# Will this change to a Trainium2 kernel pass its check?

The kernel runs 3 model parts in a row (ditl, mixerb, mamba370) on the 8 cores of one Trainium2 chip. It is written with Tile and Bass and kept as a source tree under src/, which a build step joins into one file. The check builds it, runs it in the instruction-level simulator with the race detector on, and compares the outputs with a reference. The source before the change passes.

## The change

~~~diff
--- a/src/common/stream.py
+++ b/src/common/stream.py
@@ -4,10 +4,10 @@
     def __init__(self, tc):
         self.tc, self.nc, self.turn, self.ids = tc, tc.nc, 0, {}
         self.ring = [tc.alloc_semaphore(f"stream{i}") for i in range(RING)]
-    def pid(self, queue):
-        if queue not in self.ids:
-            self.ids[queue] = queue.partition_id()
-        return self.ids[queue]
+    def pid(self, engine):
+        if engine not in self.ids:
+            self.ids[engine] = engine.partition_id()
+        return self.ids[engine]
     def burst(self, loads, queue=None, hold=None):
         queue, done, plan = queue or self.nc.sync, {}, []
         for tile, pieces in loads:
--- a/src/common/warm.py
+++ b/src/common/warm.py
@@ -1,9 +1,9 @@
-from src.common.types import P
 BANK = 7
-def fill(ctx, count, cols=512):
+def fill(ctx, count, after=None, cols=512):
     if not count:
         return
-    bank = ctx.bank(BANK, name="warm")
+    bank, ones = ctx.bank(BANK, name="warm"), ctx.sb("c.ones")
     for i in range(count):
-        ctx.nc.tensor.matmul(bank[:, 0:cols], ctx.sb("c.ident")[:], ctx.sb("c.ones")[:, 0:cols], start=True, stop=True)
+        rhs = ones[:, 0:cols] if after is None or i else after
+        ctx.nc.tensor.matmul(bank[:, 0 : rhs.shape[1]], ctx.sb("c.ident")[:], rhs, start=True, stop=True)
 
--- a/src/ditl/loads.py
+++ b/src/ditl/loads.py
@@ -12,7 +12,6 @@
         tile(2),
         tile(3),
     ])
-    ctx.stream.pid(ctx.nc.sync)
     rows = sb("d.vec.rows")
     burst([(rows, [
         (rows[0:1, :], ctx.row("ditl_b_q")),
@@ -21,6 +20,7 @@
         (rows[10:58, :], ctx.rows("ditl_b_mod")),
     ])])
     burst([(sb("d.w" + n), [(sb("d.w" + n)[:], ctx.tiles(ins["ditl_w_" + n][:, :]))]) for n in ("q", "k", "v")])
+    ctx.stream.pid(ctx.nc.sync)
     bmod = ins["ditl_b_mod"][:].rearrange("(o v p) -> o v p", o=1, p=1024)
     burst([
         (sb("d.bv"), [(sb("d.bv")[:], ctx.row("ditl_b_v"))]),
@@ -29,16 +29,11 @@
     ])
 def proj(ctx):
     ins, sb = ctx.ins, ctx.sb
-    own = ins["ditl_x"][:, :].rearrange("(a r) (b j n) -> a r j b n", a=4, j=2, n=128)
+    own = ins["ditl_x"][:, :].rearrange("(a r) d -> a r d", a=4)
     pid = ctx.stream.pid(ctx.nc.sync)
-    tile, pieces = sb("d.xown"), []
-    for j in range(2):
-        for a in range(4):
-            at = 64 * j + 16 * a
-            pieces.append((tile[at : at + 16, :].rearrange("p (b n) -> p b n", n=128), own[a, bass.ds(pid * 16, 16), j]))
     ctx.stream.burst([
         (sb("d.wo"), [(sb("d.wo")[:], ctx.tiles(ins["ditl_w_o"][:, :]))]),
-        (tile, pieces),
+        (sb("d.rows"), [(sb("d.rows")[:], own[:, bass.ds(pid * 16, 16), :])]),
         (sb("d.bo"), [(sb("d.bo")[:], ctx.row("ditl_b_o"))]),
         (sb("d.bdn"), [(sb("d.bdn")[:], ctx.row("ditl_b_down"))]),
     ])
--- a/src/ditl/norm_mid.py
+++ b/src/ditl/norm_mid.py
@@ -5,7 +5,7 @@
     x1, mv, mod, n2T = sb("d.x1"), sb("d.mv2"), sb("d.mod34"), sb("d.n2T")
     norm.row_stats(nc, mv, sb("d.st2"), [x1[:, 0:256], x1[:, 256:512]])
     mean, rstd = norm.join_halves(ctx, mv, 3)
-    warm.fill(ctx, 8)
+    warm.fill(ctx, 6)
     nc.vector.tensor_scalar(sb("d.n2")[:], x1[:], mean, rstd, OP.subtract, OP.mult)
     for half in range(2):
         bank = ctx.bank(4 + half, (P, 2, P), BF16, "n2T")
--- a/src/ditl/plan.py
+++ b/src/ditl/plan.py
@@ -11,8 +11,8 @@
         r("d.wmod01", (P, 4, 512), BF16, "start", "start"),
         r("d.wmod25", (P, 8, 512), BF16, "start", "d.attn"),
         r("d.modrow", (P, 3, 512), BF16, "start", "d.attn"),
-        r("d.modg", (8, 6144), BF16, "start", "d.attn"),
-        r("d.bmod", (1, 2, 1024), BF16, "start", "d.attn"),
+        r("d.modg", (8, 6144), BF16, "start", "d.ffn"),
+        r("d.bmod", (1, 2, 1024), BF16, "start", "d.ffn"),
         r("d.mod01", (P, 16), F32, "d.norm", "d.norm"),
         r("d.mod34", (P, 16), F32, "d.attn", "d.proj"),
         r("d.mod2", (P, 512), F32, "d.attn", "d.proj"),
@@ -30,17 +30,18 @@
         r("d.mv", (P, 4, 2), F32, "start", "d.norm"),
         r("d.rs", (P, 2, 4), F32, "start", "d.norm"),
         r("d.hT", (P, 8, 512), BF16, "d.norm", "d.qkv"),
-        r("d.qT", (P, 512), BF16, "d.qkv", "d.attn"),
+        r("d.qT", (P, 2, 512), BF16, "start", "d.attn"),
         r("d.kT", (P, 512), BF16, "d.qkv", "d.attn"),
         r("d.v", (P, 4, 2, 65), BF16, "d.qkv", "d.attn"),
         r("d.nmax", (P, 8), F32, "d.attn", "d.attn"),
-        r("d.dmax", (P, 8, P), BF16, "d.attn", "d.attn"),
+        r("d.dmax", (P, 2, 4, P), BF16, "d.attn", "d.attn"),
         r("d.pT", (P, 8, 512), BF16, "d.attn", "d.attn"),
         r("d.recip", (P, 2, 4), F32, "d.attn", "d.attn"),
         r("d.mixn", (P, 4, P), BF16, "d.attn", "d.attn"),
         r("d.mixT", (P, 512), BF16, "d.attn", "d.attn"),
         r("d.mixG", (P, 8, 64), BF16, "start", "d.proj"),
-        r("d.xown", (P, 512), BF16, "start", "d.proj"),
+        r("d.rows", (64, 1024), BF16, "start", "d.attn"),
+        r("d.xown", (P, 512), F32, "d.attn", "d.proj"),
         r("d.x1", (P, 512), F32, "d.proj", "d.out"),
         r("d.st2", (P, 2, 6), F32, "d.proj", "d.proj"),
         r("d.mv2", (P, 4), F32, "d.proj", "d.proj"),
--- a/src/ditl/proj.py
+++ b/src/ditl/proj.py
@@ -1,4 +1,10 @@
 from src.common.types import OP
+def own_rows(ctx, bank):
+    nc, sb = ctx.nc, ctx.sb
+    b, rows = ctx.bank(bank, name="own"), sb("d.rows")[:].rearrange("t (b j n) -> t j b n", j=2, n=128)
+    for j in range(2):
+        nc.tensor.matmul(b[64 * j : 64 * j + 64, :], sb("c.ident")[0:64, 0:64], rows[:, j], start=True, stop=True)
+    nc.scalar.copy(sb("d.xown")[:], b[:])
 def project(ctx):
     nc, sb = ctx.nc, ctx.sb
     x1, first = sb("d.x1"), None
--- a/src/ditl/qkv.py
+++ b/src/ditl/qkv.py
@@ -3,6 +3,8 @@
     def __init__(self, ctx):
         self.ctx = ctx
         self.q, self.k, self.v = ctx.bank(0, name="q"), ctx.bank(1, name="k"), ctx.bank(2, (P, 4, P), F32, "v")
+        ctx.nc.gpsimd.memset(ctx.sb("d.qT")[64:P, 0], 0.0)
+        ctx.nc.gpsimd.memset(ctx.sb("d.qT")[0:64, 1], 0.0)
         bias = ctx.sb("d.bv")[:].unsqueeze(1).to_broadcast([1, 4, P])
         ctx.nc.tensor.matmul(self.v[:], ctx.sb("c.ones")[0:1, 0:P], bias, start=True, stop=False)
     def add(self, i):
@@ -16,7 +18,9 @@
         nc, sb = self.ctx.nc, self.ctx.sb
         vec = sb("d.vec.cols")
         nc.gpsimd.memset(sb("d.v")[:, :, :, 64:65], 1.0)
-        nc.vector.tensor_scalar(sb("d.qT")[:], self.q[:], vec[:, 0:1], 0.125, OP.add, OP.mult)
         nc.scalar.activation(sb("d.kT")[:], self.k[:], ACT.Identity, bias=vec[:, 1:2])
+        for h in range(2):
+            e = slice(64 * h, 64 * h + 64)
+            nc.vector.tensor_scalar(sb("d.qT")[e, h], self.q[e, :], vec[e, 0:1], 0.125, OP.add, OP.mult)
         nc.scalar.copy(sb("d.v")[:, :, :, 0:64], self.v[:].rearrange("p m (h e) -> p m h e", h=2))
 
--- a/src/ditl/scores.py
+++ b/src/ditl/scores.py
@@ -1,26 +1,24 @@
+from src.common import warm
 from src.common.types import ACT, AX, OP, P
 S_BANKS = ((3, 4, 5, 6), (0, 1, 2, 3))
 T_BANKS = ((4, 5, 6, 0), (1, 2, 3, 4))
-def maxima(ctx, h):
+def maxima(ctx, h, fill):
     nc, sb = ctx.nc, ctx.sb
-    e = slice(64 * h, 64 * h + 64)
     for m in range(4):
-        at = 4 * h + m
         bank = ctx.bank(S_BANKS[h][m], name="s")
-        nc.tensor.matmul(bank[:], sb("d.qT")[e, 128 * m : 128 * m + 128], sb("d.kT")[e, :], start=True, stop=True)
-        nc.vector.tensor_reduce(sb("d.nmax")[:, at : at + 1], bank[:], AX.X, OP.max, negate=True)
-        nmax = sb("d.nmax")[:, at : at + 1]
+        nc.tensor.matmul(bank[:], sb("d.qT")[:, h, 128 * m : 128 * m + 128], sb("d.kT")[:], start=True, stop=True)
+        warm.fill(ctx, fill)
+        nmax = sb("d.nmax")[:, 4 * h + m : 4 * h + m + 1]
+        nc.vector.tensor_reduce(nmax, bank[:], AX.X, OP.max, negate=True)
         if h == 0:
-            nc.scalar.activation(sb("d.dmax")[:, at], sb("c.ident")[:], ACT.Copy, scale=nmax)
+            nc.scalar.activation(sb("d.dmax")[:, h, m], sb("c.ident")[:], ACT.Copy, scale=nmax)
         else:
-            nc.gpsimd.tensor_single_scalar(sb("d.dmax")[:, at], sb("c.ident")[:], nmax, OP.mult)
+            nc.gpsimd.tensor_single_scalar(sb("d.dmax")[:, h, m], sb("c.ident")[:], nmax, OP.mult)
 def exponentials(ctx, h):
     nc, sb = ctx.nc, ctx.sb
-    e = slice(64 * h, 64 * h + 64)
     for n in range(4):
         bank = ctx.bank(T_BANKS[h][n], name="sT")
-        nc.tensor.matmul(bank[:], sb("d.kT")[e, 128 * n : 128 * n + 128], sb("d.qT")[e, :], start=True, stop=False)
-        for m in range(4):
-            nc.tensor.matmul(bank[:, 128 * m : 128 * m + 128], sb("c.ones")[:, 0:P], sb("d.dmax")[:, 4 * h + m], start=False, stop=m == 3)
+        nc.tensor.matmul(bank[:], sb("d.kT")[:, 128 * n : 128 * n + 128], sb("d.qT")[:, h], start=True, stop=False)
+        nc.tensor.matmul(bank[:], sb("c.ones")[:, 0:P], sb("d.dmax")[:, h].rearrange("p m t -> p (m t)"), start=False, stop=True)
         nc.scalar.activation(sb("d.pT")[:, 4 * h + n], bank[:], ACT.Exp)
 
--- a/src/mamba370/loads.py
+++ b/src/mamba370/loads.py
@@ -10,7 +10,7 @@
         pieces.append((rows[8 + 4 * f : 12 + 4 * f, :], taps[:, 2048 + 128 * f : 2176 + 128 * f]))
     cols = [(sb("s.hcolb")[:, i : i + 1], ins["mamba370_" + n][:].rearrange("(p o) -> p o", o=1)) for i, n in enumerate(("dt_bias", "a_log"))]
     ctx.stream.burst([(rows, pieces), (sb("s.skip4"), [(sb("s.skip4")[:], ctx.row("mamba370_skip"))]), (sb("s.hcolb"), cols)])
-def weights(ctx):
+def weights(ctx, hold):
     ins, sb, w = ctx.ins, ctx.sb, ctx.sb("s.w")
     pid = ctx.stream.pid(ctx.nc.sync)
     ctx.stream.burst([
@@ -21,5 +21,5 @@
             (w[:, :, GATE:DT], ctx.tiles(ins["mamba370_w_z"][:, :])),
         ]),
         (sb("s.wo"), [(sb("s.wo")[:], ctx.tiles(ins["mamba370_w_o"][:, :]))]),
-    ])
+    ], hold=hold)
 
--- a/src/mamba370/plan.py
+++ b/src/mamba370/plan.py
@@ -4,24 +4,24 @@
 EARLY, SINCE = "start", "m.tok0"
 def regions():
     r = Region
-    return vectors.regions("s.vec", 26, EARLY, "d.proj", "m.tok1") + [
-        r("s.w", (P, 8, 776), BF16, SINCE, "s.proj"),
+    return vectors.regions("s.vec", 26, EARLY, "d.out", "s.proj") + [
+        r("s.w", (P, 8, 776), BF16, SINCE, "s.scan"),
         r("s.wo", (P, 2, 1024), BF16, SINCE, "s.out"),
-        r("s.skip4", (1, 4), BF16, EARLY, "d.proj"),
-        r("s.skiprow", (1, 256), BF16, EARLY, "d.proj"),
+        r("s.skip4", (1, 4), BF16, EARLY, "d.out"),
+        r("s.skiprow", (1, 256), BF16, EARLY, "d.out"),
         r("s.skip", (P, 2), F32, EARLY, "s.scan"),
-        r("s.hcolb", (4, 2), BF16, EARLY, "d.proj"),
+        r("s.hcolb", (4, 2), BF16, EARLY, "d.out"),
         r("s.hcol", (4, 4), F32, EARLY, "s.scan"),
-        r("s.diag", (P, 16, P), BF16, EARLY, "s.proj"),
+        r("s.diag", (P, 16, P), BF16, EARLY, "s.scan"),
         r("s.neg", (P, P), BF16, EARLY, "s.scan"),
         r("s.eye", (4, 8), F32, EARLY, "s.scan"),
         r("s.ones4", (4, 256), F32, EARLY, "s.scan"),
         r("s.st", (P, 8), F32, "s.proj", "s.out"),
-        r("s.sq", (P, 512), F32, "s.proj", "s.proj"),
-        r("s.n", (P, 384), BF16, "s.proj", "s.proj"),
-        r("s.nT", (P, 6, 32), BF16, "s.proj", "s.proj"),
-        r("s.nG", (P, 8, 6, 32), BF16, "start", "s.proj"),
-        r("s.u", (P, 4, 260), BF16, EARLY, "s.proj"),
+        r("s.sq", (P, 512), F32, "s.proj", "s.scan"),
+        r("s.n", (P, 384), BF16, "s.proj", "s.scan"),
+        r("s.nT", (P, 6, 32), BF16, "s.proj", "s.scan"),
+        r("s.nG", (P, 8, 6, 32), BF16, "start", "s.scan"),
+        r("s.u", (P, 4, 260), BF16, EARLY, "s.scan"),
         r("s.th", (P, 6, 256), BF16, "s.proj", "s.scan"),
         r("s.uT", (P, 4, 256), BF16, "s.proj", "s.scan"),
         r("s.gate", (P, 2, 256), BF16, "s.proj", "s.scan"),
--- a/src/mamba370/proj.py
+++ b/src/mamba370/proj.py
@@ -1,43 +1,26 @@
 from src.common.types import ACT, F32, OP, P
-from src.mamba370.config import DT, GATE
-U_BANKS, CONV_BANKS, Z_BANKS = (1, 2), (3, 4), (5, 6)
+from src.mamba370.config import GATE
+U_BANKS, CONV_BANKS, Z_BANK = {2: 1, 3: 2, 0: 3, 1: 1}, {2: 4, 3: 5, 0: 4, 1: 5}, 6
 def moving(ctx, k):
     return ctx.sb("s.nG")[:, :, k, :].rearrange("p r (a i) -> p a r i", a=2)
 def multiply(ctx, out, at, width):
     for k in range(6):
         ctx.nc.tensor.matmul(out, ctx.sb("s.w")[:, k, at : at + width], moving(ctx, k), start=k == 0, stop=k == 5)
-def conv(ctx, i, f):
-    nc, sb = ctx.nc, ctx.sb
-    u, th = sb("s.u"), sb("s.th")
-    bank = ctx.bank(U_BANKS[i % 2], (P, 256), F32, "u")
+def features(ctx, f):
+    bank = ctx.bank(U_BANKS[f], (P, 256), F32, "u")
     multiply(ctx, bank[:], 128 * f, 128)
-    nc.vector.tensor_copy(u[:, f, 4:260], bank[:])
-    bank = ctx.bank(CONV_BANKS[i % 2], (P, 256), F32, "conv")
+    ctx.nc.vector.tensor_copy(ctx.sb("s.u")[:, f, 4:260], bank[:])
+def conv(ctx, f):
+    nc, u, th = ctx.nc, ctx.sb("s.u"), ctx.sb("s.th")
+    bank = ctx.bank(CONV_BANKS[f], (P, 256), F32, "conv")
     for j in range(4):
-        nc.tensor.matmul(bank[:], sb("s.diag")[:, 4 * f + j], u[:, f, 1 + j : 257 + j], start=j == 0, stop=j == 3)
+        nc.tensor.matmul(bank[:], ctx.sb("s.diag")[:, 4 * f + j], u[:, f, 1 + j : 257 + j], start=j == 0, stop=j == 3)
     nc.scalar.activation(th[:, f], bank[:], ACT.Tanh)
-    nc.vector.scalar_tensor_tensor(sb("s.uT")[:, f], th[:, f], 1.0, bank[:], OP.add, OP.mult)
+    nc.vector.scalar_tensor_tensor(ctx.sb("s.uT")[:, f], th[:, f], 1.0, bank[:], OP.add, OP.mult)
 def gate(ctx, f):
-    nc, sb = ctx.nc, ctx.sb
-    bank = ctx.bank(Z_BANKS[f], (P, 256), F32, "z")
+    nc, th = ctx.nc, ctx.sb("s.th")
+    bank = ctx.bank(Z_BANK, (P, 256), F32, "z")
     multiply(ctx, bank[:], GATE + 128 * f, 128)
-    nc.scalar.activation(sb("s.th")[:, 4 + f], bank[:], ACT.Tanh, scale=0.5)
-    nc.vector.scalar_tensor_tensor(sb("s.gate")[:, f], sb("s.th")[:, 4 + f], 1.0, bank[:], OP.add, OP.mult)
-def steps(ctx):
-    nc, sb = ctx.nc, ctx.sb
-    dt, t, hcol, run = sb("s.dtT"), sb("s.tmp"), sb("s.hcol"), sb("s.runT")
-    bank = ctx.bank(0, (4, 256), F32, "dt")
-    multiply(ctx, bank[:], DT, 4)
-    nc.scalar.activation(t[:, 0], bank[:], ACT.Abs, bias=hcol[:, 0:1])
-    nc.vector.tensor_scalar(t[:, 3], bank[:], hcol[:, 0:1], 0.0, OP.add, OP.max)
-    nc.scalar.activation(t[:, 1], t[:, 0], ACT.Exp, scale=-1.0)
-    nc.scalar.activation(t[:, 2], t[:, 1], ACT.Ln, bias=1.0)
-    nc.vector.tensor_tensor(dt[:], t[:, 3], t[:, 2], OP.add)
-    nc.vector.tensor_single_scalar(t[:, 0], dt[:], hcol[:, 2:3], OP.mult)
-    nc.vector.tensor_tensor_scan(run[:], sb("s.ones4")[:], t[:, 0], 0.0, OP.mult, OP.add)
-    bank = ctx.bank(0, (P, 2, 8), F32, "col")
-    for a in range(2):
-        for i, src in enumerate((dt, run)):
-            nc.tensor.matmul(bank[:, a, 4 * i : 4 * i + 4], src[:, 128 * a : 128 * a + 128], sb("s.eye")[:, 4:8], start=True, stop=True)
-    nc.vector.tensor_copy(sb("s.col")[:], bank[:])
+    nc.scalar.activation(th[:, 4 + f], bank[:], ACT.Tanh, scale=0.5)
+    nc.vector.scalar_tensor_tensor(ctx.sb("s.gate")[:, f], th[:, 4 + f], 1.0, bank[:], OP.add, OP.mult)
 
--- a/src/mamba370/scan.py
+++ b/src/mamba370/scan.py
@@ -1,13 +1,12 @@
 from src.common.types import ACT, BF16, F32, OP, P
-RUN_BANKS, LINK_BANK, V_BANK, MIX_BANKS = (0, 1), 2, 3, (5, 6)
+RUN_BANKS, LINK_BANK, V_BANK, MIX_BANKS = (0, 2), 3, 4, (5, 6)
 def fade(ctx, h):
     nc, sb = ctx.nc, ctx.sb
     run, col, neg = sb("s.runT"), sb("s.col"), sb("s.neg")
     bank = ctx.bank(RUN_BANKS[h % 2], (P, 384), F32, "runb")
     minus = sb("s.eye")[:, h : h + 1].to_broadcast([4, P])
-    nc.tensor.matmul(bank[:, 0:128], minus, run[:, 0:128], start=True, stop=False)
+    nc.tensor.matmul(bank[:, 0:256], minus, run[:], start=True, stop=False)
     nc.tensor.matmul(bank[:, 0:128], sb("c.ident")[:], neg[:], start=False, stop=True)
-    nc.tensor.matmul(bank[:, 128:256], minus, run[:, 128:256], start=True, stop=True)
     nc.tensor.matmul(bank[:, 256:384], minus, run[:, 128:256], start=True, stop=False)
     nc.tensor.matmul(bank[:, 256:384], sb("c.ident")[:], neg[:], start=False, stop=True)
     for a, at in ((0, slice(0, 256)), (1, slice(256, 384))):
@@ -27,19 +26,19 @@
             nc.tensor.transpose(bank[:, a, 128 * f : 128 * f + 128], sb("s.uT")[:, f, 128 * a : 128 * a + 128], sb("c.ident")[:])
     split = lambda ap: ap.rearrange("p t (h e) -> p t h e", e=64)
     nc.vector.tensor_tensor(split(sb("s.vd")[:]), split(bank[:]), sb("s.col")[:, :, 0:4].unsqueeze(3).to_broadcast([P, 2, 4, 64]), OP.mult)
-def mix(ctx):
+def weigh(ctx, h):
+    fade = ctx.sb("s.fade")[:, h]
+    ctx.nc.vector.tensor_tensor(fade, fade, ctx.sb("s.link")[:], OP.mult)
+def mix(ctx, f):
     nc, sb = ctx.nc, ctx.sb
     fades, vd = sb("s.fade"), sb("s.vd")
-    for f in range(2):
-        bank = ctx.bank(MIX_BANKS[f], (P, 256), F32, "mix")
-        for q in range(2):
-            h, e = 2 * f + q, slice(64 * q, 64 * q + 64)
-            nc.vector.tensor_tensor(fades[:, h], fades[:, h], sb("s.link")[:], OP.mult)
-            src = slice(64 * h, 64 * h + 64)
-            nc.tensor.matmul(bank[e, 0:128], vd[:, 0, src], fades[:, h, 0:128], start=True, stop=True)
-            nc.tensor.matmul(bank[e, 128:256], vd[:, 0, src], fades[:, h, 128:256], start=True, stop=False)
-            nc.tensor.matmul(bank[e, 128:256], vd[:, 1, src], fades[:, h, 256:384], start=False, stop=True)
-        nc.vector.scalar_tensor_tensor(sb("s.mix")[:, f], sb("s.uT")[:, f], sb("s.skip")[:, f : f + 1], bank[:], OP.mult, OP.add)
-        nc.vector.scalar_tensor_tensor(sb("s.gm")[:, f], sb("s.gate")[:, f], 0.5, sb("s.mix")[:, f], OP.mult, OP.mult)
-        nc.scalar.activation(sb("s.gm2")[:, f], sb("s.gm")[:, f], ACT.Square)
+    bank = ctx.bank(MIX_BANKS[f], (P, 256), F32, "mix")
+    for q in range(2):
+        h, e = 2 * f + q, slice(64 * q, 64 * q + 64)
+        src = slice(64 * h, 64 * h + 64)
+        nc.tensor.matmul(bank[e, :], vd[:, 0, src], fades[:, h, 0:256], start=True, stop=False)
+        nc.tensor.matmul(bank[e, 128:256], vd[:, 1, src], fades[:, h, 256:384], start=False, stop=True)
+    nc.vector.scalar_tensor_tensor(sb("s.mix")[:, f], sb("s.uT")[:, f], sb("s.skip")[:, f : f + 1], bank[:], OP.mult, OP.add)
+    nc.vector.scalar_tensor_tensor(sb("s.gm")[:, f], sb("s.gate")[:, f], 0.5, sb("s.mix")[:, f], OP.mult, OP.mult)
+    nc.scalar.activation(sb("s.gm2")[:, f], sb("s.gm")[:, f], ACT.Square)
 
--- /dev/null
+++ b/src/mamba370/steps.py
@@ -0,0 +1,27 @@
+from src.common.types import ACT, F32, OP, P
+from src.mamba370.config import DT
+from src.mamba370.proj import multiply
+BANK = 0
+def start(ctx):
+    nc, sb = ctx.nc, ctx.sb
+    t, hcol = sb("s.tmp"), sb("s.hcol")
+    bank = ctx.bank(BANK, (4, 256), F32, "dt")
+    multiply(ctx, bank[:], DT, 4)
+    nc.scalar.activation(t[:, 0], bank[:], ACT.Abs, bias=hcol[:, 0:1])
+    nc.scalar.activation(t[:, 1], t[:, 0], ACT.Exp, scale=-1.0)
+    nc.scalar.activation(t[:, 2], t[:, 1], ACT.Ln, bias=1.0)
+    nc.vector.tensor_scalar(t[:, 3], bank[:], hcol[:, 0:1], 0.0, OP.add, OP.max)
+def run(ctx):
+    nc, sb = ctx.nc, ctx.sb
+    dt, t = sb("s.dtT"), sb("s.tmp")
+    nc.vector.tensor_tensor(dt[:], t[:, 3], t[:, 2], OP.add)
+    nc.vector.tensor_single_scalar(t[:, 0], dt[:], sb("s.hcol")[:, 2:3], OP.mult)
+    nc.vector.tensor_tensor_scan(sb("s.runT")[:], sb("s.ones4")[:], t[:, 0], 0.0, OP.mult, OP.add)
+def columns(ctx):
+    nc, sb = ctx.nc, ctx.sb
+    bank = ctx.bank(BANK, (P, 2, 8), F32, "col")
+    for a in range(2):
+        for i, src in enumerate((sb("s.dtT"), sb("s.runT"))):
+            nc.tensor.matmul(bank[:, a, 4 * i : 4 * i + 4], src[:, 128 * a : 128 * a + 128], sb("s.eye")[:, 4:8], start=True, stop=True)
+    nc.vector.tensor_copy(sb("s.col")[:], bank[:])
+
--- a/src/mixerb/plan.py
+++ b/src/mixerb/plan.py
@@ -3,7 +3,7 @@
 from src.common.types import BF16, F32, P
 from src.mixerb.config import BLOCKS, COLS
 SMALL, SINCE = "start", "d.ffn"
-DOWN_SINCE = {0: "d.ffn", 1: "m.tok0"}
+DOWN_SINCE = {0: "d.ffn", 1: "d.ffn"}
 def regions():
     r = Region
     out = [
@@ -12,7 +12,7 @@
     ]
     for n in BLOCKS:
         tok, ch = f"m.tok{n}", f"m.ch{n}"
-        out += vectors.regions(f"m.vec{n}", 21, SMALL, "d.proj", ch)
+        out += vectors.regions(f"m.vec{n}", 21, SMALL, "m.tok0", ch)
         out += [
             r(f"m.g{n}", (P, COLS), BF16, SMALL, tok),
             r(f"m.b{n}", (P, COLS), BF16, SMALL, tok),
--- a/src/mixerb/prep.py
+++ b/src/mixerb/prep.py
@@ -5,10 +5,9 @@
     nc, shift = ctx.nc, ctx.sb("m.shift")
     nc.vector.memset(shift[:], 0.0)
     nc.vector.tensor_copy(shift[:, 1], ctx.sb("c.ident")[:])
-    pid = ctx.stream.pid(nc.sync)
+    pid = ctx.stream.pid(nc.vector)
     flat = lambda t: t[:].rearrange("p a q -> p (a q)")
-    sel = ctx.sb("m.sel")
-    ctx.stream.burst([(sel, [(flat(sel), flat(shift)[:, bass.ds((pid < 4) * 128, 256)])])])
+    nc.vector.tensor_copy(flat(ctx.sb("m.sel")), flat(shift)[:, bass.ds((pid < 4) * 128, 256)])
 def turn(ctx, n, bank):
     vectors.columns(ctx, f"m.vec{n}", bank)
     ctx.nc.vector.tensor_copy(ctx.sb(f"m.bc{n}")[:], ctx.sb(f"m.vec{n}.cols")[:, 9:15])
--- a/src/schedule.py
+++ b/src/schedule.py
@@ -4,7 +4,7 @@
 from src.common.types import ACT, ENG
 from src.ditl import attend, config as ditl_config, down, loads as ditl_loads, mod, norm_in, norm_mid, out as ditl_out, plan as ditl_plan, proj, qkv, scores, up
 from src.mamba370 import config as mamba_config, loads as mamba_loads, norm_in as mamba_norm, out as mamba_out, plan as mamba_plan
-from src.mamba370 import prep as mamba_prep, proj as mamba_proj, scan
+from src.mamba370 import prep as mamba_prep, proj as mamba_proj, scan, steps
 from src.mixerb import channel, config as mixer_config, gather, loads as mixer_loads, out as mixer_out, plan as mixer_plan, prep as mixer_prep, token
 STAGES = ["start", "d.norm", "d.qkv", "d.attn", "d.proj", "d.ffn", "d.out", "m.tok0", "m.ch0", "m.tok1", "m.ch1", "s.proj", "s.scan", "s.out"]
 def shard_spec():
@@ -24,6 +24,7 @@
         ctx.exchange.close()
 def ditl_start(ctx):
     nc, sb, ex = ctx.nc, ctx.sb, ctx.exchange
+    ctx.stream.pid(nc.vector)
     ditl_loads.first(ctx)
     nc.scalar.preload_act_table(ACT.Exp)
     consts.build(ctx)
@@ -33,18 +34,17 @@
     mod.partial(ctx, 0, 0, nc.scalar.copy)
     ex.arrive(mod.gather(ctx, 0), [sb("d.modg")])
     ditl_loads.proj(ctx)
-    mixer_prep.select(ctx)
-    ditl_loads.up(ctx)
     for n in range(2):
         mixer_loads.small(ctx, n)
     mamba_loads.small(ctx)
-    warm.fill(ctx, 14)
+    ditl_loads.up(ctx)
+    warm.fill(ctx, 16)
     norm_in.stats(ctx)
     norm_in.normalize(ctx)
     vectors.columns(ctx, "d.vec", 2)
     mod.bias(ctx)
     mod.columns(ctx, 1, sb("d.mod01"), 0)
-    warm.fill(ctx, 6)
+    warm.fill(ctx, 4)
     project = qkv.Project(ctx)
     for k in range(8):
         norm_in.transpose(ctx, k)
@@ -55,12 +55,13 @@
     project.finish()
 def ditl_attention(ctx):
     nc, sb, ex = ctx.nc, ctx.sb, ctx.exchange
-    scores.maxima(ctx, 0)
+    warm.fill(ctx, 3)
+    scores.maxima(ctx, 0, 0)
     ex.open([sb("d.modg")])
     mod.partial(ctx, 1, 5, nc.scalar.copy)
     mod.partial(ctx, 2, 6, nc.scalar.copy)
     ex.arrive(mod.gather(ctx, 1) + mod.gather(ctx, 2), [sb("d.modg")])
-    scores.maxima(ctx, 1)
+    scores.maxima(ctx, 1, 1)
     scores.exponentials(ctx, 0)
     scores.exponentials(ctx, 1)
     ex.open([sb("d.mixG")])
@@ -68,61 +69,66 @@
     attend.values(ctx, 1)
     attend.turn(ctx)
     attend.send(ctx)
+    mixer_prep.select(ctx)
     mod.state_rows(ctx, 5, sb("d.mod2"))
     mod.columns(ctx, 6, sb("d.mod34"), 3072)
-    mod.all_rows(ctx, (3, 4), sb("d.mod5"))
-    mamba_prep.heads(ctx, 6)
-    for n in range(2):
-        mixer_prep.turn(ctx, n, 6)
-    nc.scalar.preload_act_table(ACT.Gelu_apprx_tanh)
-    warm.fill(ctx, 4)
+    proj.own_rows(ctx, 3)
+    warm.fill(ctx, 5, sb("d.mixT")[:])
 def ditl_feed_forward(ctx):
-    sb, ex = ctx.sb, ctx.exchange
+    nc, sb, ex = ctx.nc, ctx.sb, ctx.exchange
     ditl_loads.down(ctx, proj.project(ctx))
     norm_mid.normalize(ctx)
     ex.open([sb("d.h2G")])
     norm_mid.send(ctx)
-    warm.fill(ctx, 22)
+    warm.fill(ctx, 1, sb("d.n2S")[:, 7].rearrange("p k t -> p (k t)"))
+    mod.all_rows(ctx, (3, 4), sb("d.mod5"))
+    mamba_prep.heads(ctx, 6)
+    nc.scalar.preload_act_table(ACT.Gelu_apprx_tanh)
+    warm.fill(ctx, 12)
     begun = up.up(ctx)
     ditl_out.fold(ctx)
     mamba_prep.taps(ctx)
     mixer_loads.up(ctx, 0, begun)
     mixer_loads.down(ctx, 0)
     mixer_loads.up(ctx, 1)
+    mixer_loads.down(ctx, 1)
     ex.open([sb("d.partG")])
     down.down(ctx)
+    mixer_prep.turn(ctx, 0, 6)
     mixer_prep.fold(ctx, 0, 6)
-    warm.fill(ctx, 10)
-    ex.open([sb("m.xG0"), sb("m.hG0"), sb("d.y0G")], sems=2)
+    warm.fill(ctx, 5)
+    ex.open([sb("m.xG0"), sb("m.hG0"), sb("d.y0G")], sems=3)
     ditl_out.finish(ctx)
 def mixer(ctx):
     sb, ex = ctx.sb, ctx.exchange
     x = xb = sb("d.y0")
     for n in range(2):
-        got = gather.rows(ctx, sb(f"m.xG{n}"), xb)
+        hG, xG, h = sb(f"m.hG{n}"), sb(f"m.xG{n}"), sb(f"m.h{n}")
         gather.normalize(ctx, n, x)
-        got += gather.rows(ctx, sb(f"m.hG{n}"), sb(f"m.h{n}"))
-        ex.arrive(got, [sb(f"m.xG{n}"), sb(f"m.hG{n}")], block=n == 0)
+        warm.fill(ctx, 6)
+        ex.arrive(gather.rows(ctx, hG, h), [hG], block=n == 0)
+        ex.arrive(gather.rows(ctx, xG, xb, sem=1), [xG], sem=1)
         if n == 0:
-            ex.arrive(ditl_out.send(ctx, 1), [sb("d.y0G")], sem=1)
+            ex.arrive(ditl_out.send(ctx, 2), [sb("d.y0G")], sem=2)
+            mixer_prep.turn(ctx, 1, 4)
             mixer_prep.fold(ctx, 1, 4)
         else:
             mamba_prep.weights(ctx)
-        warm.fill(ctx, 18)
+        warm.fill(ctx, 12, h[:])
         begun = token.up(ctx, n)
         banks = token.down(ctx, n)
         channel.normalize(ctx, n, banks)
         if n == 0:
-            mixer_loads.down(ctx, 1, begun)
-            mamba_loads.weights(ctx)
+            mamba_loads.weights(ctx, begun)
+        else:
             ditl_out.store(ctx)
-        warm.fill(ctx, 10)
+        warm.fill(ctx, 8)
         ex.open([sb(f"m.partG{n}")])
         channel.up(ctx, n)
         channel.quarter(ctx, n, banks)
         channel.down(ctx, n)
-        warm.fill(ctx, 14)
-        ex.open([sb("m.xG1"), sb("m.hG1")] if n == 0 else [sb("s.nG"), sb("m.y1G")], sems=1 + n)
+        warm.fill(ctx, 9, sb(f"m.part{n}")[:, 1])
+        ex.open([sb("m.xG1"), sb("m.hG1")] if n == 0 else [sb("s.nG"), sb("m.y1G")], sems=2)
         x = channel.fold(ctx, n)
         xb = sb("m.y1" if n else "m.xb")
         ctx.nc.scalar.copy(xb[:], x[:, 0:384])
@@ -130,21 +136,35 @@
     nc, sb, ex = ctx.nc, ctx.sb, ctx.exchange
     nc.scalar.preload_act_table_set("natural_log_exp_and_others")
     mamba_norm.normalize(ctx)
-    ex.arrive(mamba_norm.send(ctx, 0), [sb("s.nG")])
+    ex.arrive(mamba_norm.send(ctx, 0), [sb("s.nG")], block=True)
     ex.arrive(gather.rows(ctx, sb("m.y1G"), sb("m.y1"), sem=1), [sb("m.y1G")], sem=1)
-    warm.fill(ctx, 14)
-    mamba_proj.steps(ctx)
+    warm.fill(ctx, 14, sb("s.nT")[:].rearrange("p k t -> p (k t)"))
+    steps.start(ctx)
     nc.scalar.preload_act_table(ACT.Exp)
-    for i, f in enumerate((2, 3, 0, 1)):
-        mamba_proj.conv(ctx, i, f)
-    for h in range(2):
-        scan.fade(ctx, h)
-        mamba_proj.gate(ctx, h)
-    for h in range(2, 4):
-        scan.fade(ctx, h)
+    mamba_proj.features(ctx, 2)
+    mamba_proj.features(ctx, 3)
+    steps.run(ctx)
+    mamba_proj.features(ctx, 0)
+    mamba_proj.conv(ctx, 2)
+    mamba_proj.conv(ctx, 3)
+    mamba_proj.features(ctx, 1)
+    mamba_proj.conv(ctx, 0)
+    steps.columns(ctx)
+    scan.fade(ctx, 0)
+    mamba_proj.conv(ctx, 1)
     scan.link(ctx)
+    scan.fade(ctx, 1)
     scan.scaled_values(ctx)
-    scan.mix(ctx)
+    mamba_proj.gate(ctx, 0)
+    scan.weigh(ctx, 0)
+    scan.weigh(ctx, 1)
+    scan.fade(ctx, 2)
+    scan.mix(ctx, 0)
+    mamba_proj.gate(ctx, 1)
+    scan.fade(ctx, 3)
+    scan.weigh(ctx, 2)
+    scan.weigh(ctx, 3)
+    scan.mix(ctx, 1)
     mixer_out.store(ctx)
     ex.open([sb("s.partG")])
     mamba_out.partial(ctx)
~~~

## Review

The diff changes lifetimes in three plan files and the number of semaphores in ex.open, so placement and the exchange decide much. Which lines of src/ define Region, the pool behind ctx.sb, ctx.bank, and the open, arrive and close methods?

~~~text
$ grep -rnE '^class |^    def |^def (fill|regions|place|rows|columns|partial|gather|bias|state_rows|all_rows|send|heads|taps|turn|fold|select|store)|alloc_semaphore|Region\(' src/common
src/common/warm.py:3:def fill(ctx, count, cols=512):
src/common/arena.py:4:class Region:
src/common/arena.py:5:    def __init__(self, name, shape, dtype, first, last):
src/common/arena.py:29:class Arena:
src/common/arena.py:30:    def __init__(self, sbuf, psum, regions, stages):
src/common/arena.py:36:    def __getitem__(self, name):
src/common/arena.py:41:    def bank(self, index, shape=(P, 512), dtype=F32, name="bank"):
src/common/stream.py:3:class Stream:
src/common/stream.py:4:    def __init__(self, tc):
src/common/stream.py:6:        self.ring = [tc.alloc_semaphore(f"stream{i}") for i in range(RING)]
src/common/stream.py:7:    def pid(self, queue):
src/common/stream.py:11:    def burst(self, loads, queue=None, hold=None):
src/common/consts.py:3:def regions(last):
src/common/consts.py:5:        Region("c.ident", (P, P), BF16, "start", last),
src/common/consts.py:6:        Region("c.ones", (P, 512), BF16, "start", last),
src/common/consts.py:7:        Region("c.mhalf", (P, 4), F32, "start", last),
src/common/consts.py:8:        Region("c.quarter", (1, P), BF16, "start", last),
src/common/vectors.py:3:def regions(name, count, first, used, last):
src/common/vectors.py:4:    return [Region(name + ".rows", (count, P), BF16, first, used), Region(name + ".cols", (P, count), F32, first, last)]
src/common/vectors.py:5:def columns(ctx, name, bank):
src/common/fold.py:4:def regions(last):
src/common/fold.py:6:        Region("f.m16", (P, 16), F32, "start", "start"),
src/common/fold.py:7:        Region("f.quad", (P, 2, 64), BF16, "start", last),
src/common/fold.py:8:        Region("f.mix", (P, 64), BF16, "start", last),
src/common/fold.py:9:        Region("f.all", (P, 2, 64), BF16, "start", last),
src/common/fold.py:10:        Region("f.pair", (P, P), F32, "start", last),
src/common/fold.py:11:        Region("f.diff", (P, P), F32, "start", last),
src/common/fold.py:12:        Region("f.one", (1, P), F32, "start", last),
src/common/fold.py:13:        Region("f.eps", (1, 3), F32, "start", last),
src/common/exchange.py:3:class Exchange:
src/common/exchange.py:4:    def __init__(self, tc):
src/common/exchange.py:6:    def open(self, outs, sems=1):
src/common/exchange.py:10:    def close(self):
src/common/exchange.py:14:    def gather(self, dst, src, pattern, sem=0, **sizes):
src/common/exchange.py:16:    def scatter(self, dst, src, pattern, sem=0, **sizes):
src/common/exchange.py:18:    def arrive(self, count, outs, sem=0, block=False):
src/common/context.py:3:class Ctx:
src/common/context.py:4:    def __init__(self, tc, ins, outs, arena):
src/common/context.py:7:    def sb(self, name):
src/common/context.py:9:    def bank(self, *args, **kwargs):
(43 lines in all)
~~~

The result shows that src/common/exchange.py holds open, close, gather, scatter and arrive in about 20 lines. The diff raises sems to 3 in one ex.open and splits arrivals by sem. How many semaphores does open take, who increments each, and what does block order?

~~~text
$ cat -n src/common/exchange.py | sed -n '1,60p'
1	from src.common.types import CORES
2	GROUP = [list(range(CORES))]
3	class Exchange:
4	    def __init__(self, tc):
5	        self.tc, self.block, self.cc = tc, None, None
6	    def open(self, outs, sems=1):
7	        self.close()
8	        self.block = self.tc.collective(replica_groups=GROUP, shared_outs=[o[:] for o in outs], sems=sems)
9	        self.cc = self.block.__enter__()
10	    def close(self):
11	        if self.block:
12	            self.block.__exit__(None, None, None)
13	            self.block = self.cc = None
14	    def gather(self, dst, src, pattern, sem=0, **sizes):
15	        return self.cc.remote_dma_broadcast_einops(dst, src, remote_sem=self.cc.sems[sem], repeat=pattern, sizes=sizes or None)
16	    def scatter(self, dst, src, pattern, sem=0, **sizes):
17	        return self.cc.remote_dma_broadcast_einops(dst, src, remote_sem=self.cc.sems[sem], rearrange=pattern, sizes=sizes or None)
18	    def arrive(self, count, outs, sem=0, block=False):
19	        return self.cc.wait_inc(self.cc.sems[sem], count, acquire=[o[:] for o in outs], block_collective=block)
~~~

In src/common/arena.py lines 4 to 45 hold Region, Arena and bank, which decide where each tile of the changed plans lies. How are offsets chosen from first and last stages?

~~~text
$ cat -n src/common/arena.py | sed -n '1,60p'
1	from src.common.types import F32, P, PSUM, size_of
2	LIMIT = 207 * 1024
3	BANK = 2048
4	class Region:
5	    def __init__(self, name, shape, dtype, first, last):
6	        self.name, self.shape, self.dtype, self.first, self.last = name, list(shape), dtype, first, last
7	        n = size_of(dtype)
8	        for d in shape[1:]:
9	            n *= d
10	        self.bytes = (n + 63) // 64 * 64
11	        self.offset = None
12	def pack(regions, stages):
13	    index = {s: i for i, s in enumerate(stages)}
14	    placed, top = [], 0
15	    for r in sorted(regions, key=lambda r: -r.bytes):
16	        a, b = index[r.first], index[r.last]
17	        assert a <= b, r.name
18	        busy = sorted((q.offset, q.offset + q.bytes) for q in placed if index[q.first] <= b and a <= index[q.last])
19	        at = 0
20	        for lo, hi in busy:
21	            if at + r.bytes <= lo:
22	                break
23	            at = max(at, hi)
24	        r.offset = at
25	        placed.append(r)
26	        top = max(top, at + r.bytes)
27	    assert top <= LIMIT, f"the plan needs {top} bytes of SBUF"
28	    return top
29	class Arena:
30	    def __init__(self, sbuf, psum, regions, stages):
31	        self.sbuf, self.psum = sbuf, psum
32	        self.used = pack(regions, stages)
33	        self.regions = {r.name: r for r in regions}
34	        assert len(self.regions) == len(regions), "two regions with one name"
35	        self.tiles, self.count = {}, 0
36	    def __getitem__(self, name):
37	        if name not in self.tiles:
38	            r = self.regions[name]
39	            self.tiles[name] = self.sbuf.tile(r.shape, r.dtype, name=name.replace(".", "_"), tag=name, offset=r.offset)
40	        return self.tiles[name]
41	    def bank(self, index, shape=(P, 512), dtype=F32, name="bank"):
42	        self.count += 1
43	        tag = f"{name}{self.count}"
44	        return self.psum.tile(list(shape), dtype, name=tag, tag=tag, offset=index * BANK)
45	def open_pools(stack, tc):
46	    sbuf = stack.enter_context(tc.tile_pool(name="arena", bufs=1))
47	    psum = stack.enter_context(tc.tile_pool(name="banks", bufs=1, space=PSUM))
48	    return sbuf, psum
~~~

Exchange passes sems to tc.collective and block to wait_inc; pack can give tiles whose stages do not meet the same bytes, so a use after a region's last stage is the first hazard. Others: ditl_out.store moved to m.tok1, select moved to d.attn, SBUF growth, three semaphores, partial stop flags. Which last stages do the tiles in src/ditl/plan.py carry?

~~~text
$ cat -n src/ditl/plan.py | sed -n '1,75p'
1	from src.common import vectors
2	from src.common.arena import Region
3	from src.common.types import BF16, F32, P
4	def regions():
5	    r = Region
6	    return vectors.regions("d.vec", 58, "start", "d.norm", "d.ffn") + [
7	        *(r(f"d.in{m}", (P, 1024), BF16, "start", "d.norm") for m in range(4)),
8	        r("d.condb", (P, 1), BF16, "start", "start"),
9	        r("d.cond", (P, 2), F32, "start", "start"),
10	        r("d.sc", (P, 32), BF16, "start", "d.attn"),
11	        r("d.wmod01", (P, 4, 512), BF16, "start", "start"),
12	        r("d.wmod25", (P, 8, 512), BF16, "start", "d.attn"),
13	        r("d.modrow", (P, 3, 512), BF16, "start", "d.attn"),
14	        r("d.modg", (8, 6144), BF16, "start", "d.attn"),
15	        r("d.bmod", (1, 2, 1024), BF16, "start", "d.attn"),
16	        r("d.mod01", (P, 16), F32, "d.norm", "d.norm"),
17	        r("d.mod34", (P, 16), F32, "d.attn", "d.proj"),
18	        r("d.mod2", (P, 512), F32, "d.attn", "d.proj"),
19	        r("d.mod5", (P, 1024), BF16, "d.attn", "d.ffn"),
20	        r("d.bv", (1, P), BF16, "start", "d.qkv"),
21	        r("d.bo", (1, 1024), BF16, "start", "d.proj"),
22	        r("d.bdn", (1, 1024), BF16, "start", "d.out"),
23	        r("d.wq", (P, 8, P), BF16, "start", "d.qkv"),
24	        r("d.wk", (P, 8, P), BF16, "start", "d.qkv"),
25	        r("d.wv", (P, 8, P), BF16, "start", "d.qkv"),
26	        r("d.wo", (P, 8, 1024), BF16, "start", "d.proj"),
27	        r("d.wup", (P, 8, 1024), BF16, "start", "d.ffn"),
28	        r("d.wdn", (P, 8, 1024), BF16, "start", "d.ffn"),
29	        r("d.st", (P, 4, 2, 6), F32, "start", "d.norm"),
30	        r("d.mv", (P, 4, 2), F32, "start", "d.norm"),
31	        r("d.rs", (P, 2, 4), F32, "start", "d.norm"),
32	        r("d.hT", (P, 8, 512), BF16, "d.norm", "d.qkv"),
33	        r("d.qT", (P, 512), BF16, "d.qkv", "d.attn"),
34	        r("d.kT", (P, 512), BF16, "d.qkv", "d.attn"),
35	        r("d.v", (P, 4, 2, 65), BF16, "d.qkv", "d.attn"),
36	        r("d.nmax", (P, 8), F32, "d.attn", "d.attn"),
37	        r("d.dmax", (P, 8, P), BF16, "d.attn", "d.attn"),
38	        r("d.pT", (P, 8, 512), BF16, "d.attn", "d.attn"),
39	        r("d.recip", (P, 2, 4), F32, "d.attn", "d.attn"),
40	        r("d.mixn", (P, 4, P), BF16, "d.attn", "d.attn"),
41	        r("d.mixT", (P, 512), BF16, "d.attn", "d.attn"),
42	        r("d.mixG", (P, 8, 64), BF16, "start", "d.proj"),
43	        r("d.xown", (P, 512), BF16, "start", "d.proj"),
44	        r("d.x1", (P, 512), F32, "d.proj", "d.out"),
45	        r("d.st2", (P, 2, 6), F32, "d.proj", "d.proj"),
46	        r("d.mv2", (P, 4), F32, "d.proj", "d.proj"),
47	        r("d.n2", (P, 512), BF16, "d.proj", "d.proj"),
48	        r("d.n2T", (P, 8, 64), BF16, "d.proj", "d.proj"),
49	        r("d.n2S", (P, 8, 8, 32), BF16, "d.proj", "d.ffn"),
50	        r("d.h2G", (P, 8, 8, 32), BF16, "start", "d.ffn"),
51	        r("d.hid", (P, 8, 256), BF16, "d.ffn", "d.ffn"),
52	        r("d.part", (P, 2, 1024), BF16, "d.ffn", "d.out"),
53	        r("d.partG", (P, 2, 1024), BF16, "start", "d.out"),
54	        r("d.y0", (P, 512), BF16, "d.out", "m.tok0"),
55	        r("d.y0G", (P, 4, 2, 512), BF16, "start", "m.ch0"),
56	    ]
~~~

The plan gives d.y0G last stage m.ch0 at line 55, while the diff moves ditl_out.store into the n == 1 branch, stage m.tok1; d.modg and d.bmod now reach d.ffn, as mod.all_rows likely needs. Which tiles in src/mixerb/plan.py begin at m.tok1 or later, and how long do m.shift, m.sel, m.bc and m.part live?

~~~text
$ cat -n src/mixerb/plan.py | sed -n '1,60p'
1	from src.common import vectors
2	from src.common.arena import Region
3	from src.common.types import BF16, F32, P
4	from src.mixerb.config import BLOCKS, COLS
5	SMALL, SINCE = "start", "d.ffn"
6	DOWN_SINCE = {0: "d.ffn", 1: "m.tok0"}
7	def regions():
8	    r = Region
9	    out = [
10	        r("m.shift", (P, 3, P), BF16, "start", "s.out"),
11	        r("m.sel", (P, 2, P), BF16, "start", "m.tok1"),
12	    ]
13	    for n in BLOCKS:
14	        tok, ch = f"m.tok{n}", f"m.ch{n}"
15	        out += vectors.regions(f"m.vec{n}", 21, SMALL, "d.proj", ch)
16	        out += [
17	            r(f"m.g{n}", (P, COLS), BF16, SMALL, tok),
18	            r(f"m.b{n}", (P, COLS), BF16, SMALL, tok),
19	            r(f"m.wtu{n}", (P, 2, 384), BF16, SINCE, tok),
20	            r(f"m.wtd{n}", (P, 3, P), BF16, SINCE, tok),
21	            r(f"m.btd{n}", (1, P), BF16, SMALL, tok),
22	            r(f"m.wup{n}", (P, 6, 768), BF16, SINCE, ch),
23	            r(f"m.wdn{n}", (P, 6, 768), BF16, DOWN_SINCE[n], ch),
24	            r(f"m.bdn{n}", (1, 768), BF16, SMALL, ch),
25	            r(f"m.bc{n}", (P, 6), BF16, SMALL, "m.tok0"),
26	            r(f"m.bup{n}", (P, 6), F32, SINCE, ch),
27	            r(f"m.st{n}", (P, 2, 6), F32, tok, ch),
28	            r(f"m.mv{n}", (P, 4), F32, tok, tok),
29	            r(f"m.mw{n}", (P, 4), F32, tok, ch),
30	            r(f"m.c{n}", (P, COLS), F32, tok, tok),
31	            r(f"m.h{n}", (P, COLS), BF16, tok, tok),
32	            r(f"m.hG{n}", (P, 2, 2, COLS), BF16, "start", tok),
33	            r(f"m.xG{n}", (P, 2, 2, COLS), BF16, "start", tok),
34	            r(f"m.u{n}", (P, 3, 2, COLS), BF16, tok, tok),
35	            r(f"m.h2{n}", (P, 2, COLS), BF16, tok, ch),
36	            r(f"m.hT{n}", (P, 6, P), BF16, ch, ch),
37	            r(f"m.hid{n}", (P, 6, P), BF16, ch, ch),
38	            r(f"m.xq{n}", (P, 2, COLS), F32, ch, ch),
39	            r(f"m.part{n}", (P, 2, COLS), BF16, ch, ch),
40	            r(f"m.partG{n}", (P, 2, COLS), BF16, "start", ch),
41	        ]
42	    return out + [
43	        r("m.xb", (P, COLS), BF16, "m.ch0", "m.tok1"),
44	        r("m.y1", (P, COLS), BF16, "m.ch1", "s.out"),
45	        r("m.y1G", (P, 2, 2, COLS), BF16, "start", "s.scan"),
46	    ]
~~~

m.shift lives to s.out and m.sel to m.tok1, so moving select opens no lifetime hazard; m.c1, m.h1, m.u1 and m.h21 begin at m.tok1 and may share bytes with d.y0G. What are the sizes and stages of the mamba370 tiles, so that pack can be worked through for d.y0G and the SBUF limit?

~~~text
$ cat -n src/mamba370/plan.py | sed -n '1,60p'
1	from src.common import vectors
2	from src.common.arena import Region
3	from src.common.types import BF16, F32, P
4	EARLY, SINCE = "start", "m.tok0"
5	def regions():
6	    r = Region
7	    return vectors.regions("s.vec", 26, EARLY, "d.proj", "m.tok1") + [
8	        r("s.w", (P, 8, 776), BF16, SINCE, "s.proj"),
9	        r("s.wo", (P, 2, 1024), BF16, SINCE, "s.out"),
10	        r("s.skip4", (1, 4), BF16, EARLY, "d.proj"),
11	        r("s.skiprow", (1, 256), BF16, EARLY, "d.proj"),
12	        r("s.skip", (P, 2), F32, EARLY, "s.scan"),
13	        r("s.hcolb", (4, 2), BF16, EARLY, "d.proj"),
14	        r("s.hcol", (4, 4), F32, EARLY, "s.scan"),
15	        r("s.diag", (P, 16, P), BF16, EARLY, "s.proj"),
16	        r("s.neg", (P, P), BF16, EARLY, "s.scan"),
17	        r("s.eye", (4, 8), F32, EARLY, "s.scan"),
18	        r("s.ones4", (4, 256), F32, EARLY, "s.scan"),
19	        r("s.st", (P, 8), F32, "s.proj", "s.out"),
20	        r("s.sq", (P, 512), F32, "s.proj", "s.proj"),
21	        r("s.n", (P, 384), BF16, "s.proj", "s.proj"),
22	        r("s.nT", (P, 6, 32), BF16, "s.proj", "s.proj"),
23	        r("s.nG", (P, 8, 6, 32), BF16, "start", "s.proj"),
24	        r("s.u", (P, 4, 260), BF16, EARLY, "s.proj"),
25	        r("s.th", (P, 6, 256), BF16, "s.proj", "s.scan"),
26	        r("s.uT", (P, 4, 256), BF16, "s.proj", "s.scan"),
27	        r("s.gate", (P, 2, 256), BF16, "s.proj", "s.scan"),
28	        r("s.dtT", (4, 256), F32, "s.proj", "s.scan"),
29	        r("s.tmp", (4, 4, 256), F32, "s.proj", "s.scan"),
30	        r("s.runT", (4, 256), F32, "s.proj", "s.scan"),
31	        r("s.col", (P, 2, 8), F32, "s.proj", "s.scan"),
32	        r("s.link", (P, 384), BF16, "s.scan", "s.scan"),
33	        r("s.fade", (P, 4, 384), BF16, "s.scan", "s.scan"),
34	        r("s.vd", (P, 2, 256), BF16, "s.scan", "s.scan"),
35	        r("s.mix", (P, 2, 256), F32, "s.scan", "s.scan"),
36	        r("s.gm", (P, 2, 256), BF16, "s.scan", "s.out"),
37	        r("s.gm2", (P, 2, 256), BF16, "s.scan", "s.out"),
38	        r("s.part", (P, 2056), BF16, "s.out", "s.out"),
39	        r("s.partG", (P, 2056), BF16, "start", "s.out"),
40	        r("s.y2", (P, 512), BF16, "s.out", "s.out"),
41	        r("s.y2G", (P, 2, 2, 512), BF16, "start", "s.out"),
42	    ]
~~~

Those lines make s.w 12416 bytes and first fit puts wo, wup, wdn at 0 to 49152 and modg to 61440. Who reads d.y0G, d.y0, d.xown, d.modg, m.sel and m.shift, and which engine or queue does each use?

~~~text
$ grep -rnE 'd\.y0"|d\.y0G"|d\.xown"|d\.modg"|d\.bmod"|m\.sel"|m\.shift"|d\.mod5"|m\.bc|d\.qT"|d\.dmax"|def (store|send|rows|all_rows|heads|turn|fold)\(|LDQ|outs\[' src
src/ditl/proj.py:17:        nc.vector.tensor_tensor(x1[:, at], x1[:, at], sb("d.xown")[:, at], OP.add)
src/ditl/plan.py:14:        r("d.modg", (8, 6144), BF16, "start", "d.attn"),
src/ditl/plan.py:15:        r("d.bmod", (1, 2, 1024), BF16, "start", "d.attn"),
src/ditl/plan.py:19:        r("d.mod5", (P, 1024), BF16, "d.attn", "d.ffn"),
src/ditl/plan.py:33:        r("d.qT", (P, 512), BF16, "d.qkv", "d.attn"),
src/ditl/plan.py:37:        r("d.dmax", (P, 8, P), BF16, "d.attn", "d.attn"),
src/ditl/plan.py:43:        r("d.xown", (P, 512), BF16, "start", "d.proj"),
src/ditl/plan.py:54:        r("d.y0", (P, 512), BF16, "d.out", "m.tok0"),
src/ditl/plan.py:55:        r("d.y0G", (P, 4, 2, 512), BF16, "start", "m.ch0"),
src/ditl/mod.py:16:        ctx.sb("d.modg")[0:8, 2048 * c : 2048 * c + 2048], ctx.sb("d.modrow")[0:128:32, c, :], "R g f -> S R (g f)")
src/ditl/mod.py:27:        nc.tensor.matmul(b[:, k : k + 1], sb("d.modg")[:, at : at + 128], sb("c.ones")[0:8, 0:1], start=True, stop=True)
src/ditl/mod.py:36:        nc.tensor.matmul(out, sb("c.ones")[0:8, 0:64], split(sb("d.modg")[:, 2048:3072])[:, j], start=True, stop=False)
src/ditl/mod.py:37:        nc.tensor.matmul(out, sb("c.ones")[0:1, 0:64], split(sb("d.bmod")[:, 0])[:, j], start=False, stop=True)
src/ditl/mod.py:39:def all_rows(ctx, banks, dst):
src/ditl/mod.py:43:        nc.tensor.matmul(b[:], sb("c.ones")[0:8, 0:P], sb("d.modg")[:, 5120 + 512 * c : 5632 + 512 * c], start=True, stop=False)
src/ditl/mod.py:44:        nc.tensor.matmul(b[:], sb("c.ones")[0:1, 0:P], sb("d.bmod")[:, 1, at], start=False, stop=True)
src/ditl/norm_mid.py:22:def send(ctx):
src/ditl/scores.py:10:        nc.tensor.matmul(bank[:], sb("d.qT")[e, 128 * m : 128 * m + 128], sb("d.kT")[e, :], start=True, stop=True)
src/ditl/scores.py:14:            nc.scalar.activation(sb("d.dmax")[:, at], sb("c.ident")[:], ACT.Copy, scale=nmax)
src/ditl/scores.py:16:            nc.gpsimd.tensor_single_scalar(sb("d.dmax")[:, at], sb("c.ident")[:], nmax, OP.mult)
src/ditl/scores.py:22:        nc.tensor.matmul(bank[:], sb("d.kT")[e, 128 * n : 128 * n + 128], sb("d.qT")[e, :], start=True, stop=False)
src/ditl/scores.py:24:            nc.tensor.matmul(bank[:, 128 * m : 128 * m + 128], sb("c.ones")[:, 0:P], sb("d.dmax")[:, 4 * h + m], start=False, stop=m == 3)
src/ditl/loads.py:28:        (sb("d.bmod"), [(sb("d.bmod")[:, i], bmod[:, 2 + 3 * i]) for i in range(2)]),
src/ditl/loads.py:34:    tile, pieces = sb("d.xown"), []
src/ditl/attend.py:10:def turn(ctx):
src/ditl/attend.py:19:def send(ctx):
src/ditl/qkv.py:19:        nc.vector.tensor_scalar(sb("d.qT")[:], self.q[:], vec[:, 0:1], 0.125, OP.add, OP.mult)
src/ditl/out.py:2:def fold(ctx):
src/ditl/out.py:5:        nc.vector.tensor_tensor(sb("d.wdn")[:, k], sb("d.wdn")[:, k], sb("d.mod5")[:], OP.mult)
src/ditl/out.py:6:    nc.vector.tensor_tensor(sb("d.bdn")[:], sb("d.bdn")[:], sb("d.mod5")[0:1, :], OP.mult)
src/ditl/out.py:17:    nc.vector.tensor_tensor(sb("d.y0")[:], bank[:], sb("d.x1")[:], OP.add)
src/ditl/out.py:18:def send(ctx, sem):
src/ditl/out.py:19:    y0G, y0 = ctx.sb("d.y0G"), ctx.sb("d.y0")
src/ditl/out.py:22:def store(ctx):
src/ditl/out.py:23:    dst = ctx.outs[0][:, :].rearrange("(a p) (b j n) -> a j p b n", a=4, j=2, n=128)
src/ditl/out.py:26:            ctx.nc.sync.dma_start(out=dst[a, j], in_=ctx.sb("d.y0G")[:, a, j, :].rearrange("p (b n) -> p b n", n=128))
src/mixerb/channel.py:43:def fold(ctx, n):
src/mixerb/plan.py:10:        r("m.shift", (P, 3, P), BF16, "start", "s.out"),
src/mixerb/plan.py:11:        r("m.sel", (P, 2, P), BF16, "start", "m.tok1"),
src/mixerb/plan.py:25:            r(f"m.bc{n}", (P, 6), BF16, SMALL, "m.tok0"),
(64 lines in all)
~~~

store reads d.y0G alone, on nc.sync (src/ditl/out.py 22-26); all_rows reads d.modg and d.bmod, both extended. The exchange hazard is open: where does lib define collective, wait_inc, block_collective, the limit on sems and their clearing?

~~~text
$ grep -rnE 'block_collective|def collective|def wait_inc|shared_outs|sems: int|sems=|num_sems|remote_sem' lib/concourse
(library or docs, not printed)
~~~

The grep pointed to lib/concourse/open_sends.py line 656, a refusal text about a blocking wait, and to tile_rust.pyi line 695; it did not show the definition of tc.collective, the sems limit or the clearing. What do the docs say of block_collective, of wait_inc, of the sems of a collective and of the order between its blocks?

~~~text
$ grep -rnE 'block_collective|wait_inc|shared_outs|open.send' docs
(library or docs, not printed)
~~~

Line 329 of docs/trainium-docs/programming-models/02-tile.md asks that a wait_inc follow the core's own sends of the counted set and come ahead of the next collective whose replica_groups and stream match, or that is given the same semaphore; the hunks keep that. The lines did not show block_collective, the sems limit or clearing, which stay open. select leaves the stream and mamba_loads.weights gains hold; how does burst in src/common/stream.py reuse its ring semaphores and use hold?

~~~text
$ cat -n src/common/stream.py | sed -n '1,50p'
1	from concourse import mybir
2	RING = 28
3	class Stream:
4	    def __init__(self, tc):
5	        self.tc, self.nc, self.turn, self.ids = tc, tc.nc, 0, {}
6	        self.ring = [tc.alloc_semaphore(f"stream{i}") for i in range(RING)]
7	    def pid(self, queue):
8	        if queue not in self.ids:
9	            self.ids[queue] = queue.partition_id()
10	        return self.ids[queue]
11	    def burst(self, loads, queue=None, hold=None):
12	        queue, done, plan = queue or self.nc.sync, {}, []
13	        for tile, pieces in loads:
14	            sem = self.ring[self.turn % RING]
15	            self.turn += 1
16	            done[(sem, 16 * len(pieces))] = [tile[:]]
17	            plan += [(sem, *piece) for piece in pieces]
18	        with self.tc.tile_critical(name=f"burst{self.turn}", done=done) as section:
19	            for sem, out, in_ in plan:
20	                queue.dma_start(out=out, in_=in_).then_inc(sem, 16)
21	        if hold is not None:
22	            info = mybir.DependencyInfo(mybir.DependencyClass.Sync, mybir.DependencyReason.DATA)
23	            self.tc.add_manual_dep(section, hold.ins.name, info, reason="hold the stream")
~~~

burst takes one of 28 ring semaphores for each loaded tile and tells tile_critical a count of 16 per piece; nothing in those 23 lines waits before a reuse, and hold adds a dependency. Dropping select's load shifts the later ring positions. What do the docs say tile_critical does when a semaphore of done is used again, and about stop?

~~~text
$ grep -rnE 'done=|`done`|second section|reus|same semaphore|stop=|`stop`|not stopped|group is open' docs/trainium-docs/programming-models/02-tile.md
(library or docs, not printed)
~~~

Line 147 of 02-tile.md says that done counts start at the section's entry and sections may share a semaphore; stop had no match in that page and stays open. Which tiles does each burst load, and which code writes d.n2S, d.mixT and m.part before the new fills read them?

~~~text
$ grep -rnE 'burst\(|^ +\((sb\(|tile,|rows,|w,).*\[|^ +tile\([0-3]\)|hold|begun =|return first|n2S"|m\.part\{|mixT"' src
src/ditl/proj.py:13:                begun = nc.tensor.matmul(bank[64 * j : 64 * j + 64, 0:256], sb("d.mixG")[:, r], wo[:, r, j, b], start=False, stop=r == 7)
src/ditl/proj.py:18:    return first
src/ditl/plan.py:41:        r("d.mixT", (P, 512), BF16, "d.attn", "d.attn"),
src/ditl/plan.py:49:        r("d.n2S", (P, 8, 8, 32), BF16, "d.proj", "d.ffn"),
src/ditl/norm_mid.py:24:    slots = sb("d.n2S")
src/ditl/up.py:9:            begun = nc.tensor.matmul(bank[:, 0:256], sb("d.wup")[:, k, 128 * f : 128 * f + 128], h2[:, :, k, :], start=k == 0, stop=k == 7)
src/ditl/up.py:14:    return first
src/ditl/loads.py:7:    burst([
src/ditl/loads.py:8:        (sb("d.condb"), [(sb("d.condb")[:], ins["ditl_cond"][:, :].rearrange("o (p f) -> (o p) f", f=1))]),
src/ditl/loads.py:9:        tile(0),
src/ditl/loads.py:10:        (sb("d.wmod01"), [(sb("d.wmod01")[:], wmod[:, 0:4])]),
src/ditl/loads.py:11:        tile(1),
src/ditl/loads.py:12:        tile(2),
src/ditl/loads.py:13:        tile(3),
src/ditl/loads.py:17:    burst([(rows, [
src/ditl/loads.py:23:    burst([(sb("d.w" + n), [(sb("d.w" + n)[:], ctx.tiles(ins["ditl_w_" + n][:, :]))]) for n in ("q", "k", "v")])
src/ditl/loads.py:25:    burst([
src/ditl/loads.py:26:        (sb("d.bv"), [(sb("d.bv")[:], ctx.row("ditl_b_v"))]),
src/ditl/loads.py:27:        (sb("d.wmod25"), [(sb("d.wmod25")[:], wmod[:, 4:12])]),
src/ditl/loads.py:28:        (sb("d.bmod"), [(sb("d.bmod")[:, i], bmod[:, 2 + 3 * i]) for i in range(2)]),
src/ditl/loads.py:39:    ctx.stream.burst([
src/ditl/loads.py:40:        (sb("d.wo"), [(sb("d.wo")[:], ctx.tiles(ins["ditl_w_o"][:, :]))]),
src/ditl/loads.py:42:        (sb("d.bo"), [(sb("d.bo")[:], ctx.row("ditl_b_o"))]),
src/ditl/loads.py:43:        (sb("d.bdn"), [(sb("d.bdn")[:], ctx.row("ditl_b_down"))]),
src/ditl/loads.py:46:    ctx.stream.burst([(ctx.sb("d.wup"), [(ctx.sb("d.wup")[:], ctx.tiles(ctx.ins["ditl_w_up"][:, :]))])])
src/ditl/loads.py:47:def down(ctx, hold):
src/ditl/loads.py:48:    ctx.stream.burst([(ctx.sb("d.wdn"), [(ctx.sb("d.wdn")[:], ctx.tiles(ctx.ins["ditl_w_down"][:, :]))])], hold=hold)
src/ditl/attend.py:12:    bank = ctx.bank(0, (P, 4, P), BF16, "mixT")
src/ditl/attend.py:16:    mixT = sb("d.mixT")[:].rearrange("p (s a i) -> p s a i", a=4, i=16)
src/ditl/attend.py:20:    got = ctx.exchange.scatter(ctx.sb("d.mixG")[:], ctx.sb("d.mixT")[:], "R p (S t) -> S p R t")
src/mixerb/channel.py:32:    part, partG, got = sb(f"m.part{n}"), sb(f"m.partG{n}"), 0
src/mixerb/plan.py:39:            r(f"m.part{n}", (P, 2, COLS), BF16, ch, ch),
src/mixerb/loads.py:14:    ctx.stream.burst([
src/mixerb/loads.py:20:def up(ctx, n, hold=None):
src/mixerb/loads.py:22:    ctx.stream.burst([
src/mixerb/loads.py:26:    ], hold=hold)
src/mixerb/loads.py:27:def down(ctx, n, hold=None):
src/mixerb/loads.py:28:    ctx.stream.burst([one(ctx, f"m.wdn{n}", ctx.tiles(ctx.ins[f"mixerb_w_c{n}down"][:, :]))], hold=hold)
src/mixerb/token.py:11:                begun = nc.tensor.matmul(bank[:, j, 0:COLS], sb(f"m.wtu{n}")[:, a, 128 * f : 128 * f + 128], hG[:, a, j, :], start=a == 0, stop=a == 1)
src/mixerb/token.py:14:    return first
(51 lines in all)
~~~

The lines listed thirteen loads in four opening bursts, then wo, bo and bdn, with line 41 of src/ditl/loads.py between them not listed; src/mixerb/loads.py lines 15 to 19 were not shown, so exact late ring positions stay open. They named writers of d.mixT and m.part only in part, and d.n2S[:, 7] stays open. block_collective, the sems limit, stop and the shape rule of the d.rows load stay open too. Does the check pass?

## Verdict

1. The change moves work between stages, pads d.qT, loads d.rows plainly and rearranges it with a matmul, splits arrivals over semaphores and drops select's load.
2. Lifetimes: all_rows reads d.modg and d.bmod (mod.py 43-44), now kept to d.ffn. m.shift and m.sel outlive the moved select. The row tiles of the moved vectors, and s.w and s.nG, which the mamba gate multiplies, have extended stages.
3. The weightiest risk: ditl_out.store reads d.y0G in m.tok1, yet plan.py line 55 ends it at m.ch0. By first fit, wo, wup and wdn fill 3 x 16384 = 49152, d.modg ends at 49152 + 12288 = 61440, and four 9216-byte weights end at 98304, where d.y0G lies. m.u1 fits at 12416 behind s.w; the other m.tok1 tiles fit below 61440. No bytes are likely shared, so the short lifetime is harmless.
4. Exchange: semaphores 0, 1 and 2 match sems=3, and 0 and 1 match sems=2. Each arrive follows its own send. The meaning of block and the sems limit were not read; likely harmless.
5. Stream: done counts start at section entry, so sections may share a semaphore. Exact ring pairs stay open; likely ordered.
6. Banks: in the new scan order each reused bank is read by earlier traced code. Partial stop flags repeat the earlier scores form, without a rule read.
7. Padded zeros keep scores equal; d.rows gives the same row order. The d.n2S slot and DMA shape stay open. Likely passes.

Forecast: passes.

## The check

~~~text
tile_stack_ditl_mixerb_mamba370.py: 42 modules, 1280 lines
Relative error of output 0 in the simulator: 2.562e-03
Relative error of output 1 in the simulator: 4.789e-03
Relative error of output 2 in the simulator: 6.506e-03
1 passed
~~~

## What the pass rests on

The check passed with errors of 2.562e-03, 4.789e-03 and 6.506e-03, so the changed kernel passes this check, though the output does not say why. In the changed mixer, m.hG and m.xG arrive on separate semaphores. What does concourse/tile.py say of two arrival sets on one collective semaphore, of the sems limit and of block_collective?

~~~text
$ grep -rnE 'def wait_inc|block_collective|def collective\(|sems\[|same semaphore|share a sem|another set|SemaphoreRace' lib/concourse/tile.py
(library or docs, not printed)
~~~

The grep pointed to wait_inc at line 727 of lib/concourse/tile.py, with block_collective at 746 and 771; it showed that the blocking wait executes on Pool and that, on one of the block's own semaphores, the form without block_collective executes nothing itself, but no rule on two sets or on the sems limit. Does lines 727 to 806 say how counts of successive waits on one semaphore add up?

~~~text
$ cat -n lib/concourse/tile.py | sed -n '727,806p'
(library or docs, not printed)
~~~

Lines 727 to 806 of concourse/tile.py say that a blocking wait holds the same collective's later sends until the count is reached, and that what this core later reads or writes in the acquire buffers waits for the arrivals; they gave no rule on adding counts. The mixer line of src/schedule.py sends m.xG on semaphore 1. Does the check fail when m.xG shares semaphore 0 with m.hG?

The second semaphore keeps the arrivals of m.xG out of the count that readers of m.hG wait for. On semaphore 0 for both, a fast core that has sent its m.hG rows can add its m.xG increments on a peer before a slow core's m.hG rows arrive there. The peer's count for m.hG, not blocking at n == 1, can then be reached by the wrong increments, and token.up may read rows that have not arrived. The race detector should name a semaphore race.

~~~diff
--- a/src/schedule.py
+++ b/src/schedule.py
@@ -107,7 +107,7 @@
         gather.normalize(ctx, n, x)
         warm.fill(ctx, 6)
         ex.arrive(gather.rows(ctx, hG, h), [hG], block=n == 0)
-        ex.arrive(gather.rows(ctx, xG, xb, sem=1), [xG], sem=1)
+        ex.arrive(gather.rows(ctx, xG, xb), [xG])
         if n == 0:
             ex.arrive(ditl_out.send(ctx, 2), [sb("d.y0G")], sem=2)
             mixer_prep.turn(ctx, 1, 4)
~~~

The build should succeed, and the run should end in a SemaphoreRace on the collective semaphore that m.hG and m.xG share, since increments for m.xG can meet the wait for m.hG.

~~~text
tile_stack_ditl_mixerb_mamba370.py: 42 modules, 1280 lines
E   concourse.bass_interp.WorkerRaceCondition: Worker process crashed during simulation: 1 (exit code 1), 2 (exit code 1), 3 (exit code 1), 4 (exit code 1), 5 (exit code 1), 6 (exit code 1), 7 (exit code 1), 8 (exit code 1)
E   Worker 1 raised bass_rust.SemaphoreRace: core 7 (I-1088) increments semaphore 134:collective_5_88 from 36 to 38 and is ordered neither after Pool (I-1087)'s wait for it >= 32 nor after core 5 (I-1085) (incremented it to 2), core 5 (I-1086) (incremented it to 4), core 4 (I-1085) (incremented it to 6), core 2 (I-1085) (incremented it to 8), core 4 (I-1086) (incremented it to 10), core 2 (I-1086) (incremented it to 12), core 1 (I-1085) (incremented it to 14), core 1 (I-1086) (incremented it to 16), core 3 (I-1085) (incremented it to 18), core 3 (I-1086) (incremented it to 20), core 0 (I-1085) (incremented it to 22), core 0 (I-1086) (incremented it to 24), core 7 (I-1085) (incremented it to 26), core 7 (I-1086) (incremented it to 28), core 6 (I-1085) (incremented it to 30), core 6 (I-1086) (incremented it to 32), which that wait counted: on hardware it may land first and be what that wait saw instead.
E   (The other workers' errors are in this exception's `raised`, and on stderr.)
1 failed
~~~

## Why

In the mixer loop of src/schedule.py, the changed kernel counts m.hG arrivals on semaphore 0 and m.xG arrivals on semaphore 1, and it passed. With m.xG moved to semaphore 0 as well, the run ended in a SemaphoreRace: core 7's increment of collective_5_88 from 36 to 38, likely for m.xG, was ordered neither after Pool's wait for at least 32 nor after the increments which that wait counted, so it may be what that wait saw. That wait is likely the blocking m.hG arrive at n == 0; the message does not show n == 1. No run isolates the other edits, such as the later ditl_out.store. Here m.hG and m.xG held when one arrive counted both on one semaphore (before the change) or two arrives used two, and failed when two arrives shared one.

Read before the verdict: src/common/exchange.py:1-60, src/common/arena.py:1-60, src/ditl/plan.py:1-75, src/mixerb/plan.py:1-60, src/mamba370/plan.py:1-60, src/common/stream.py:1-50.
